# Will this change to a Trainium2 kernel pass its check?

The kernel runs 3 model parts in a row (persimmon, moonl, qwen317) on the 8 cores of one Trainium2 chip. It is written with Tile and Bass and kept as a source tree under src/, which a build step joins into one file. The check builds it, runs it in the instruction-level simulator with the race detector on, and compares the outputs with a reference. The source before the change passes.

## The change

~~~diff
--- a/src/common/stream.py
+++ b/src/common/stream.py
@@ -11,4 +11,12 @@
         sp.dma_start(dst, src).then_inc(sem, 16)
         self.count += 1
         return Mark(sem, 16 * lap + 16)
+class Batch:
+    def __init__(self, job, engine, name):
+        self.engine, self.sem, self.count = engine, job.tc.alloc_semaphore(name), 0
+    def load(self, dst, src):
+        self.engine.dma_start(dst, src).then_inc(self.sem, 16)
+        self.count += 1
+    def landed(self):
+        return Mark(self.sem, 16 * self.count)
 
--- a/src/common/tables.py
+++ b/src/common/tables.py
@@ -1,6 +1,7 @@
 import numpy as np
 from src.common.arena import BF16, F32
 from src.common.order import hold
+from src.common.stream import Batch
 P = 128
 OUT_OF_SIGHT = -1e30
 SEL = 80
@@ -14,8 +15,9 @@
     table[np.arange(P), SWAP + (np.arange(P) ^ 32)] = 1.0
     source = nc.inline_tensor(table, name="tables")
     job.touch(m.table32, m.table16)
-    landed = job.stream.load(m.table32[:], source[:, :])
-    hold(job.dve, landed)
+    batch = Batch(job, job.act, "tables_landed")
+    batch.load(m.table32[:], source[:, :])
+    hold(job.dve, batch.landed())
     job.tables_ready = job.V.tick(job.dve.tensor_copy(m.table16[:], m.table32[:]))
     job.ident = m.table16[:, :P]
     job.causal = m.table16[:, P : 2 * P]
@@ -27,17 +29,17 @@
 def vectors(job, names):
     m, at, first = job.mem, 0, {}
     job.touch(m.vec_rows)
-    marks = []
+    batch = Batch(job, job.act, "vectors_landed")
     for name in names:
         src = job.ins[name]
         n = src.shape[0] // P
-        marks.append(job.stream.load(m.vec_rows[at : at + n, :], src.rearrange("(n p) -> n p", p=P)))
+        batch.load(m.vec_rows[at : at + n, :], src.rearrange("(n p) -> n p", p=P))
         first[name], at = at, at + n
-    job.vec_first, job.vec_count, job.vec_marks = first, at, marks
+    job.vec_first, job.vec_count, job.vec_landed = first, at, batch.landed()
 def columns(job, bank):
     m, n = job.mem, job.vec_count
     job.touch(m.vec_rows, m.vec_cols, bank.pair)
-    hold(job.pe, job.tables_ready, *job.vec_marks)
+    hold(job.pe, job.tables_ready, job.vec_landed)
     flipped = job.P.tick(job.pe.transpose(bank.b16[:, :n], m.vec_rows[:n, :], job.ident[:n, :n]))
     hold(job.dve, flipped)
     bank.free = job.cols_ready = job.V.tick(job.dve.tensor_copy(m.vec_cols[:, :n], bank.b16[:, :n]))
--- a/src/persimmon/norm_in.py
+++ b/src/persimmon/norm_in.py
@@ -1,9 +1,13 @@
 from concourse import mybir
 from src.common.norms import layer_stats
 from src.common.order import hold
-from src.common.tables import column
 from src.persimmon.config import BLOCKS, EPS
 Op, Act = mybir.AluOpType, mybir.ActivationFunctionType
+def columns(job):
+    m = job.mem
+    job.touch(m.norm_cols16, m.norm_cols)
+    hold(job.dve, *job.norm_cols_marks)
+    job.norm_cols_ready = job.V.tick(job.dve.tensor_copy(m.norm_cols[:], m.norm_cols16[:]))
 def norm_tile(job, t):
     m, dve = job.mem, job.dve
     job.touch(m.room)
@@ -12,27 +16,27 @@
     mean, scale, ready = layer_stats(job, [x[:, 512 * i : 512 * i + 512] for i in range(4)], EPS, m.room)
     hold(dve, ready)
     return job.V.tick(dve.tensor_scalar(x, x, mean, scale, Op.subtract, Op.mult))
-def flip_half(job, half, normed, banks, share):
-    m, pe = job.mem, job.pe
-    job.touch(m.table16, m.vec_cols)
-    marks = []
-    hold(pe, *normed)
-    for pair in range(BLOCKS // 2):
-        bank = banks.next()
+def flip_tiles(job, tiles, normed, banks, every):
+    m, pe, width = job.mem, job.pe, 128 * len(tiles)
+    per_bank, marks = 1024 // width, []
+    job.touch(m.table16, m.norm_cols)
+    hold(pe, job.tables_ready, *normed)
+    for first in range(0, BLOCKS, per_bank):
+        bank, ks = banks.next(), range(first, min(first + per_bank, BLOCKS))
         job.touch(bank.pair)
         hold(pe, bank.free)
-        for k in range(2):
-            for j in range(3):
-                src = m.x[:, 3 * half + j, 128 * (2 * pair + k) : 128 * (2 * pair + k) + 128]
-                at = 384 * k + 128 * j
+        for k in ks:
+            for j, t in enumerate(tiles):
+                at = width * (k - first) + 128 * j
+                src = m.x[:, t, :].rearrange("p (c k) -> p k c", k=BLOCKS)[:, k, :]
                 last = pe.transpose(bank.b16[:, at : at + 128], src, job.ident)
         full = job.P.tick(last)
-        on_dve = share and pair % 2
-        hold(job.dve if on_dve else job.act, full, job.cols_ready)
-        for k in range(2):
-            block = 2 * pair + k
-            out, src = m.hT[:, block, 384 * half : 384 * half + 384], bank.b16[:, 384 * k : 384 * k + 384]
-            gain, bias = column(job, "persimmon_g_a", block), column(job, "persimmon_b_a", block)
+        on_dve = first // per_bank % every == every - 1
+        hold(job.dve if on_dve else job.act, full, job.norm_cols_ready)
+        for k in ks:
+            out = m.hT[:, k, 128 * tiles[0] : 128 * tiles[0] + width]
+            src = bank.b16[:, width * (k - first) : width * (k - first) + width]
+            gain, bias = m.norm_cols[:, 0, k : k + 1], m.norm_cols[:, 1, k : k + 1]
             if on_dve:
                 bank.free = job.V.tick(job.dve.tensor_scalar(out, src, gain, bias, Op.mult, Op.add))
             else:
--- /dev/null
+++ b/src/persimmon/opening.py
@@ -0,0 +1,48 @@
+from src.common import norms, tables
+from src.common.order import hold
+from src.persimmon import middle, norm_in, plan
+from src.persimmon.qkv import project
+from src.persimmon.rotate import Rotation
+from src.persimmon.rotate import tables as turn_tables
+GROUPS = {0: ((0,), 2), 1: ((1, 2), 2), 3: ((3, 4, 5), 4)}
+def projections(job, vectors):
+    m = job.mem
+    job.act.preload_act_table_set("natural_log_exp_and_others")
+    plan.load_inputs(job)
+    tables.build(job)
+    tables.vectors(job, vectors)
+    norms.constants(job)
+    plan.load_weights(job)
+    flip_banks, job.v_marks, job.qkT_marks = m.ring(4, 5, 6, 7), [None] * 6, [None] * 6
+    rotation, sets, normed, flipped = Rotation(job), {}, {}, {}
+    normed[0] = norm_in.norm_tile(job, 0)
+    norm_in.columns(job)
+    turn_tables(job)
+    for t in range(6):
+        if t in GROUPS:
+            tiles, every = GROUPS[t]
+            for later in tiles:
+                if later not in normed:
+                    normed[later] = norm_in.norm_tile(job, later)
+            marks = norm_in.flip_tiles(job, tiles, [normed[i] for i in tiles], flip_banks, every)
+            flipped.update(dict.fromkeys(tiles, marks))
+        qk_bank, v_bank = m.banks[2 * (t % 2)], m.banks[2 * (t % 2) + 1]
+        full = project(job, t, flipped[t], qk_bank, v_bank)
+        if t == 0:
+            tables.columns(job, flip_banks.next())
+        if t:
+            rotation.finish(sets[t - 1])
+        sets[t] = rotation.begin(t, full, qk_bank, v_bank)
+        for later in {0: (), 1: (3, 4), 2: (5,)}.get(t, ()):
+            normed[later] = norm_in.norm_tile(job, later)
+        if t:
+            rotation.flip(t - 1, sets[t - 1], flip_banks.next())
+    rotation.finish(sets[5])
+    rotation.flip(5, sets[5], flip_banks.next())
+    bias = plan.load_wide_bias(job, "b_o")
+    own = [plan.load_own_rows(job, half, ()) for half in range(2)]
+    hold(job.pool, sets[5].ready, sets[5].flipped)
+    job.seeded = [middle.seed(job, half, [bias, *own[half]]) for half in range(2)]
+    job.result([m.x, m.hT], [sets[5].flipped])
+    return full
+
--- a/src/persimmon/plan.py
+++ b/src/persimmon/plan.py
@@ -7,7 +7,7 @@
     **{f"persimmon_b_{n}": (EIGHT,) for n in ("q", "k", "v", "up")},
     **{f"persimmon_w_{n}": (EIGHT, None) for n in ("o", "down")},
 }
-VECTORS = [f"persimmon_{n}" for n in ("g_a", "b_a", "g_m", "b_m", "b_up")]
+VECTORS = [f"persimmon_{n}" for n in ("g_m", "b_m", "b_up")]
 def place(mem):
     put = mem.place
     put("x", (128, 6, 2048), BF16, 0, (0, 0))
@@ -34,6 +34,8 @@
     put("turn_b", (128, 6, 2, 32), F32, 176256, (0, 0))
     put("angles", (128, 2, 6, 16), BF16, 177792, (0, 0))
     put("head_gain", (128, 2, 64), BF16, 178176, (0, 0))
+    put("norm_cols16", (128, 2, 16), BF16, 179968, (0, 0))
+    put("norm_cols", (128, 2, 16), F32, 180032, (0, 0))
     put("qkv_bias", (128, 768), BF16, 178432, (0, 0))
     put("table32", (128, 560), F32, 181248, (0, 0))
     put("vec_rows", (128, 128), BF16, 183488, (0, 0))
@@ -56,18 +58,13 @@
     put("eps", (128, 2), F32, 210784, (0, 11))
 def load_inputs(job):
     m, ins, load = job.mem, job.ins, job.stream.load
-    job.touch(m.wqkv, m.qkv_bias, m.head_gain, m.angles)
+    job.touch(m.wqkv, m.qkv_bias, m.head_gain, m.angles, m.norm_cols16)
     x = ins["persimmon_x"]
-    job.x_marks = [load(m.x[:, t, :], x[128 * t : 128 * t + 128, :]) for t in range(3)]
-    job.wqkv_marks = [[] for _ in range(4)]
-    for part in range(4):
-        if part == 2:
-            job.x_marks += [load(m.x[:, t, :], x[128 * t : 128 * t + 128, :]) for t in range(3, 6)]
-        for j, n in enumerate("qkv"):
-            w = ins[f"persimmon_w_{n}"].rearrange("(k p) c -> p k c", p=128)
-            ks = slice(4 * part, 4 * part + 4)
-            job.wqkv_marks[part].append(load(m.wqkv[:, ks, 256 * j : 256 * j + 256], w[:, ks, :]))
-    job.bias_marks = []
+    tile = lambda t: load(m.x[:, t, :], x[128 * t : 128 * t + 128, :])
+    job.x_marks = [tile(0)]
+    cols = [load(m.norm_cols16[:, j, :], ins[f"persimmon_{n}"].rearrange("(p k) -> p k", k=16)) for j, n in enumerate(("g_a", "b_a"))]
+    job.x_marks += [tile(1), tile(2)]
+    job.norm_cols_marks, job.bias_marks = cols, []
     for j, n in enumerate("qkv"):
         b = ins[f"persimmon_b_{n}"].rearrange("(o c) -> o c", o=1).broadcast_to([128, 256])
         job.bias_marks.append(load(m.qkv_bias[:, 256 * j : 256 * j + 256], b))
@@ -76,6 +73,13 @@
         job.bias_marks.append(load(m.head_gain[:, j, :], g))
     for j, n in enumerate(("cos", "sin")):
         job.bias_marks.append(load(m.angles[:, j], ins[f"persimmon_{n}"].rearrange("(t p) c -> p t c", p=128)))
+    job.wqkv_marks = [[] for _ in range(4)]
+    for part in range(4):
+        for j, n in enumerate("qkv"):
+            w = ins[f"persimmon_w_{n}"].rearrange("(p k) c -> p k c", k=16)
+            ks = slice(4 * part, 4 * part + 4)
+            job.wqkv_marks[part].append(load(m.wqkv[:, ks, 256 * j : 256 * j + 256], w[:, ks, :]))
+    job.x_marks += [tile(t) for t in range(3, 6)]
 def load_weights(job):
     m, ins, load = job.mem, job.ins, job.stream.load
     job.touch(m.wo, m.wup, m.wdn)
--- a/src/persimmon/rotate.py
+++ b/src/persimmon/rotate.py
@@ -43,11 +43,10 @@
         s.squared = job.A.tick(act.activation(s.squares[:], s.qk[:], Act.Square))
         v_bank.free = job.V.tick(dve.tensor_tensor(m.v[:, t, :], v_bank.f32[:, :256], m.qkv_bias[:, 512:], Op.add))
         job.v_marks[t] = v_bank.free
-        hold(dve, qk, job.turn_ready)
         four = lambda ap: ap.rearrange("p (j h) e -> p j h e", j=2)
         spread = lambda ap: ap.unsqueeze(2).broadcast_to([128, 2, 4, ap.shape[-1]])
-        turned = job.V.tick(dve.tensor_tensor(four(s.turned[:]), four(s.qk[:]), spread(m.turn_a[:, t]), Op.mult))
-        hold(pool, qk, job.turn_ready)
+        hold(pool, qk, job.turn_ready, s.ready)
+        turned = job.G.tick(pool.tensor_tensor(four(s.turned[:]), four(s.qk[:]), spread(m.turn_a[:, t]), Op.mult))
         for to, other, _ in PARTS:
             crossed = four(s.crossed[:, :, to])
             last = job.G.tick(pool.tensor_tensor(crossed, four(s.qk[:, :, other]), spread(m.turn_b[:, t, :, to]), Op.mult))
--- a/src/schedule.py
+++ b/src/schedule.py
@@ -1,6 +1,4 @@
-from src.common import norms, tables
 from src.common.arena import BF16
-from src.common.order import hold
 from src.moonl import attention as m_attention
 from src.moonl import config as m_config
 from src.moonl import enter as m_enter
@@ -12,12 +10,9 @@
 from src.persimmon import attention as p_attention
 from src.persimmon import middle as p_middle
 from src.persimmon import mlp as p_mlp
-from src.persimmon import norm_in as p_norm
+from src.persimmon import opening as p_opening
 from src.persimmon import plan as p_plan
 from src.persimmon import tail as p_tail
-from src.persimmon.qkv import project
-from src.persimmon.rotate import Rotation
-from src.persimmon.rotate import tables as turn_tables
 from src.qwen317 import attend as q_attend
 from src.qwen317 import enter as q_enter
 from src.qwen317 import finish as q_finish
@@ -25,38 +20,9 @@
 from src.qwen317 import prepare as q_prepare
 from src.qwen317 import project as q_project
 def persimmon_projections(job):
-    m = job.mem
     with job.section():
-        job.act.preload_act_table_set("natural_log_exp_and_others")
-        norms.constants(job)
-        tables.build(job)
-        tables.vectors(job, p_plan.VECTORS + m_plan.VECTORS + q_plan.VECTORS)
-        p_plan.load_inputs(job)
-        p_plan.load_weights(job)
-        flip_banks, job.v_marks, job.qkT_marks = m.ring(4, 5, 6, 7), [None] * 6, [None] * 6
-        tables.columns(job, flip_banks.next())
-        rotation, open_sets = Rotation(job), {}
-        normed = [p_norm.norm_tile(job, t) for t in range(3)]
-        turn_tables(job)
-        flipped = p_norm.flip_half(job, 0, normed, flip_banks, share=True)
-        for t in range(6):
-            if t == 3:
-                flipped = p_norm.flip_half(job, 1, normed[3:], flip_banks, share=False)
-            qk_bank, v_bank = m.banks[2 * (t % 2)], m.banks[2 * (t % 2) + 1]
-            full = project(job, t, flipped, qk_bank, v_bank)
-            open_sets[t] = rotation.begin(t, full, qk_bank, v_bank)
-            if t < 3:
-                normed.append(p_norm.norm_tile(job, t + 3))
-            rotation.finish(open_sets[t])
-            if t:
-                rotation.flip(t - 1, open_sets[t - 1], flip_banks.next())
-        rotation.flip(5, open_sets[5], flip_banks.next())
-        bias = p_plan.load_wide_bias(job, "b_o")
-        own = [p_plan.load_own_rows(job, half, ()) for half in range(2)]
-        hold(job.pool, open_sets[5].ready, open_sets[5].flipped)
-        job.seeded = [p_middle.seed(job, half, [bias, *own[half]]) for half in range(2)]
-        m_plan.load_projections(job, [full])
-        job.result([m.x, m.hT], [open_sets[5].flipped])
+        projected = p_opening.projections(job, p_plan.VECTORS + m_plan.VECTORS + q_plan.VECTORS)
+        m_plan.load_projections(job, [projected])
 def persimmon_block(job):
     m, x = job.mem, job.exchange
     received = [getattr(m, f"recv{i}") for i in range(6)]
~~~

## Review

The diff adds Batch to src/common/stream.py, where several DMA loads raise one semaphore by 16 each and landed() returns one Mark on 16 times the count. How does the unchanged Stream pick its semaphore, its lap and its queue, and does anything there limit how many loads may share one semaphore?

~~~text
$ cat -n src/common/stream.py | sed -n '1,20p'
1	from src.common.order import Mark, hold
2	class Stream:
3	    def __init__(self, job, depth):
4	        self.job, self.depth, self.count = job, depth, 0
5	        self.sems = [job.tc.alloc_semaphore(f"load{i}") for i in range(depth)]
6	    def load(self, dst, src, after=()):
7	        sp, lap, sem = self.job.sp, self.count // self.depth, self.sems[self.count % self.depth]
8	        if lap:
9	            sp.wait_ge(sem, 16 * lap)
10	        hold(sp, *after)
11	        sp.dma_start(dst, src).then_inc(sem, 16)
12	        self.count += 1
13	        return Mark(sem, 16 * lap + 16)
~~~

Stream takes semaphore count modulo depth and makes sp wait for the earlier lap before it reuses one; nothing there limits how many loads share a semaphore. The diff also moves the turned multiply in src/persimmon/rotate.py from dve to pool. Which tiles do s.turned, s.crossed and s.qk occupy, who reads them, and which marks order those reads?

~~~text
$ cat -n src/persimmon/rotate.py | sed -n '1,80p'
1	from concourse import mybir
2	from src.common.norms import inverse_root
3	from src.common.order import Ring, hold
4	from src.persimmon.config import EPS, HEAD, SCALE, TILES, TURN
5	Op, Act = mybir.AluOpType, mybir.ActivationFunctionType
6	AX = mybir.AxisListType
7	PARTS = ((slice(0, TURN), slice(TURN, 2 * TURN), -1.0), (slice(TURN, 2 * TURN), slice(0, TURN), 1.0))
8	def tables(job):
9	    m, pool, G = job.mem, job.pool, job.G
10	    job.touch(m.turn_a, m.turn_b, m.angles, m.head_gain)
11	    hold(pool, *job.bias_marks)
12	    cos, sin = m.angles[:, 0], m.angles[:, 1]
13	    for j, scale in ((0, SCALE), (1, 1.0)):
14	        every = lambda cut: m.head_gain[:, j, cut].unsqueeze(1).broadcast_to([128, TILES, cut.stop - cut.start])
15	        rest = slice(2 * TURN, HEAD)
16	        for to, other, sign in PARTS:
17	            pool.tensor_tensor(m.turn_a[:, :, j, to], cos, every(to), Op.mult)
18	            last = G.tick(pool.tensor_tensor(m.turn_b[:, :, j, to], sin, every(other), Op.mult))
19	            hold(pool, last)
20	            last = G.tick(pool.tensor_scalar(m.turn_b[:, :, j, to], m.turn_b[:, :, j, to], sign * scale, None, Op.mult))
21	        last = G.tick(pool.tensor_copy(m.turn_a[:, :, j, rest], every(rest)))
22	        if scale != 1.0:
23	            hold(pool, last)
24	            last = G.tick(pool.tensor_scalar(m.turn_a[:, :, j, :], m.turn_a[:, :, j, :], scale, None, Op.mult))
25	    job.turn_ready = last
26	class Scratch:
27	    def __init__(self, m, i):
28	        self.qk, self.turned, self.squares = (getattr(m, f"{n}{i}") for n in ("qk", "turned", "squares"))
29	        self.crossed, self.qkr, self.sums = (getattr(m, f"{n}{i}") for n in ("crossed", "qkr", "qk_sums"))
30	        self.tensors = (self.qk, self.turned, self.squares, self.crossed, self.qkr, self.sums)
31	        self.squared = self.reduced = self.summed = self.flipped = self.ready = None
32	class Rotation:
33	    def __init__(self, job):
34	        self.job, self.sets = job, Ring([Scratch(job.mem, i) for i in range(2)])
35	    def begin(self, t, full, qk_bank, v_bank):
36	        job, m, s = self.job, self.job.mem, self.sets.next()
37	        dve, act, pool = job.dve, job.act, job.pool
38	        job.touch(m.qkv_bias, m.v, m.turn_a, m.turn_b, qk_bank.pair, v_bank.pair, *s.tensors)
39	        hold(dve, full, s.squared, s.summed, *job.bias_marks)
40	        flat = s.qk[:].rearrange("p h e -> p (h e)")
41	        qk = qk_bank.free = job.V.tick(dve.tensor_tensor(flat, qk_bank.f32, m.qkv_bias[:, :512], Op.add))
42	        hold(act, qk, s.reduced)
43	        s.squared = job.A.tick(act.activation(s.squares[:], s.qk[:], Act.Square))
44	        v_bank.free = job.V.tick(dve.tensor_tensor(m.v[:, t, :], v_bank.f32[:, :256], m.qkv_bias[:, 512:], Op.add))
45	        job.v_marks[t] = v_bank.free
46	        hold(dve, qk, job.turn_ready)
47	        four = lambda ap: ap.rearrange("p (j h) e -> p j h e", j=2)
48	        spread = lambda ap: ap.unsqueeze(2).broadcast_to([128, 2, 4, ap.shape[-1]])
49	        turned = job.V.tick(dve.tensor_tensor(four(s.turned[:]), four(s.qk[:]), spread(m.turn_a[:, t]), Op.mult))
50	        hold(pool, qk, job.turn_ready)
51	        for to, other, _ in PARTS:
52	            crossed = four(s.crossed[:, :, to])
53	            last = job.G.tick(pool.tensor_tensor(crossed, four(s.qk[:, :, other]), spread(m.turn_b[:, t, :, to]), Op.mult))
54	        hold(pool, turned, last)
55	        both = s.turned[:, :, : 2 * TURN]
56	        s.summed = job.G.tick(pool.tensor_tensor(both, both, s.crossed[:], Op.add))
57	        return s
58	    def finish(self, s):
59	        job, dve = self.job, self.job.dve
60	        sums, scale = s.sums[:, :8], s.sums[:, 8:]
61	        hold(dve, s.squared)
62	        s.reduced = job.V.tick(dve.tensor_reduce(sums, s.squares[:], AX.X, Op.add))
63	        ready = inverse_root(job, scale, sums, 1.0 / HEAD, EPS, s.reduced)
64	        hold(dve, ready, s.summed, s.flipped)
65	        out = s.qkr[:].rearrange("p (h e) -> p h e", h=8)
66	        spread = scale.unsqueeze(2).broadcast_to([128, 8, HEAD])
67	        s.ready = job.V.tick(dve.tensor_tensor(out, s.turned[:], spread, Op.mult))
68	    def flip(self, t, s, bank):
69	        job, m, pe = self.job, self.job.mem, self.job.pe
70	        job.touch(m.qkT, m.table16, bank.pair, s.qkr)
71	        hold(pe, s.ready, bank.free)
72	        for j in range(4):
73	            last = pe.transpose(bank.b16[:, 128 * j : 128 * j + 128], s.qkr[:, 128 * j : 128 * j + 128], job.ident)
74	        s.flipped = job.P.tick(last)
75	        hold(job.act, s.flipped)
76	        src = bank.b16[:, :512].rearrange("p (j i) -> p j i", j=4)
77	        bank.free = job.A.tick(job.act.activation(m.qkT[:, :, 128 * t : 128 * t + 128], src, Act.Copy))
78	        job.qkT_marks[t] = bank.free
~~~

rotate.py shows finish reading s.turned on dve at line 67 and begin rewriting it; the changed pool hold names s.ready, so that order follows emission. The lines did not show which bytes these tiles occupy. From the diff's put lines and its new k-interleaved m.hT: which src lines read hT, g_a, b_a, vec_marks, turn_ready, or place tiles at 176000 to 185999?

~~~text
$ grep -rnE '\bhT\b|_[gb]_a\b|"[gb]_a"|vec_marks|turn_ready|\b(17[6-9]|18[0-5])[0-9]{3}\b|vec_first|flip_half' src
src/qwen317/plan.py:9:VECTORS = ["qwen317_g_a"]
src/qwen317/enter.py:33:    at = job.vec_first["qwen317_g_a"]
src/moonl/plan.py:14:VECTORS = [f"moonl_{n}" for n in ("g_a", "g_c", "g_m")]
src/schedule.py:41:        flipped = p_norm.flip_half(job, 0, normed, flip_banks, share=True)
src/schedule.py:44:                flipped = p_norm.flip_half(job, 1, normed[3:], flip_banks, share=False)
src/schedule.py:59:        job.result([m.x, m.hT], [open_sets[5].flipped])
src/schedule.py:124:                own, flipped = m_enter.norm_flip(job, half, rows, "moonl_g_a", flips, job.tail_marks[half])
src/common/tables.py:36:    job.vec_first, job.vec_count, job.vec_marks = first, at, marks
src/common/tables.py:40:    hold(job.pe, job.tables_ready, *job.vec_marks)
src/common/tables.py:45:    at = job.vec_first[name] + k
src/persimmon/norm_in.py:15:def flip_half(job, half, normed, banks, share):
src/persimmon/norm_in.py:34:            out, src = m.hT[:, block, 384 * half : 384 * half + 384], bank.b16[:, 384 * k : 384 * k + 384]
src/persimmon/norm_in.py:35:            gain, bias = column(job, "persimmon_g_a", block), column(job, "persimmon_b_a", block)
src/persimmon/mlp.py:27:            bias = m.vec_cols[:, job.vec_first["persimmon_b_up"] + h :][:, :1]
src/persimmon/plan.py:10:VECTORS = [f"persimmon_{n}" for n in ("g_a", "b_a", "g_m", "b_m", "b_up")]
src/persimmon/plan.py:16:    put("hT", (128, 16, 768), BF16, 24576, (0, 0))
src/persimmon/plan.py:34:    put("turn_b", (128, 6, 2, 32), F32, 176256, (0, 0))
src/persimmon/plan.py:35:    put("angles", (128, 2, 6, 16), BF16, 177792, (0, 0))
src/persimmon/plan.py:36:    put("head_gain", (128, 2, 64), BF16, 178176, (0, 0))
src/persimmon/plan.py:37:    put("qkv_bias", (128, 768), BF16, 178432, (0, 0))
src/persimmon/plan.py:38:    put("table32", (128, 560), F32, 181248, (0, 0))
src/persimmon/plan.py:39:    put("vec_rows", (128, 128), BF16, 183488, (0, 0))
src/persimmon/plan.py:46:        put(f"send{i}", (128, 2048), BF16, 181248 + 4096 * i, (1, 11))
src/persimmon/rotate.py:25:    job.turn_ready = last
src/persimmon/rotate.py:46:        hold(dve, qk, job.turn_ready)
src/persimmon/rotate.py:50:        hold(pool, qk, job.turn_ready)
src/persimmon/qkv.py:11:        rows, first, last = m.hT[:, k, 128 * t : 128 * t + 128], k == 0, k == BLOCKS - 1
~~~

The grep gave the readers: m.hT is written in norm_in.py and read in qkv.py; vec_marks lives in tables.py alone; turn_ready is held in rotate.py alone. Hazard one is shared bytes at 179968 to 180159. Reading around the diff's hunks in src/persimmon/plan.py: which tiles bound those bytes, with which lifetimes, and how many loads does persimmon put ahead of the weights?

~~~text
$ cat -n src/persimmon/plan.py | sed -n '1,80p'
1	import concourse.bass as bass
2	from src.common import attend
3	from src.common.arena import BF16, F32
4	EIGHT = ("core_a", "core_b", "hbm")
5	SHARDS = {
6	    **{f"persimmon_w_{n}": (None, EIGHT) for n in ("q", "k", "v", "up")},
7	    **{f"persimmon_b_{n}": (EIGHT,) for n in ("q", "k", "v", "up")},
8	    **{f"persimmon_w_{n}": (EIGHT, None) for n in ("o", "down")},
9	}
10	VECTORS = [f"persimmon_{n}" for n in ("g_a", "b_a", "g_m", "b_m", "b_up")]
11	def place(mem):
12	    put = mem.place
13	    put("x", (128, 6, 2048), BF16, 0, (0, 0))
14	    put("gathered0", (128, 8, 16, 48), BF16, 0, (1, 4))
15	    put("gathered1", (128, 8, 16, 48), BF16, 12288, (1, 4))
16	    put("hT", (128, 16, 768), BF16, 24576, (0, 0))
17	    for i in range(6):
18	        put(f"recv{i}", (128, 2048), BF16, 24576 + 4096 * i, (1, 11))
19	    put("wqkv", (128, 16, 768), BF16, 49152, (0, 0))
20	    put("wup", (128, 16, 1024), BF16, 73728, (0, 4))
21	    put("wdn", (128, 8, 2048), BF16, 106496, (0, 6))
22	    put("wo", (128, 2, 2048), BF16, 139264, (0, 2))
23	    put("qkT", (128, 4, 768), BF16, 147456, (0, 2))
24	    put("v", (128, 6, 256), BF16, 153600, (0, 2))
25	    put("hidT", (128, 8, 6, 128), BF16, 139264, (3, 6))
26	    for i in range(2):
27	        put(f"qk{i}", (128, 8, 64), F32, 156672 + 2048 * i, (0, 0))
28	        put(f"turned{i}", (128, 8, 64), F32, 160768 + 2048 * i, (0, 0))
29	        put(f"squares{i}", (128, 8, 64), F32, 164864 + 2048 * i, (0, 0))
30	        put(f"crossed{i}", (128, 8, 32), F32, 168960 + 1024 * i, (0, 0))
31	        put(f"qkr{i}", (128, 512), BF16, 171008 + 1024 * i, (0, 0))
32	        put(f"qk_sums{i}", (128, 16), F32, 173056 + 64 * i, (0, 0))
33	    put("turn_a", (128, 6, 2, 64), F32, 173184, (0, 0))
34	    put("turn_b", (128, 6, 2, 32), F32, 176256, (0, 0))
35	    put("angles", (128, 2, 6, 16), BF16, 177792, (0, 0))
36	    put("head_gain", (128, 2, 64), BF16, 178176, (0, 0))
37	    put("qkv_bias", (128, 768), BF16, 178432, (0, 0))
38	    put("table32", (128, 560), F32, 181248, (0, 0))
39	    put("vec_rows", (128, 128), BF16, 183488, (0, 0))
40	    put("res0", (48, 2048), F32, 156672, (1, 7))
41	    put("res1", (48, 2048), F32, 164864, (1, 7))
42	    for i in range(2):
43	        put(f"relu{i}", (128, 384), F32, 151552 + 1536 * i, (3, 4))
44	    attend.place(mem, "p_", 173056, (1, 2))
45	    for i in range(3):
46	        put(f"send{i}", (128, 2048), BF16, 181248 + 4096 * i, (1, 11))
47	    put("flipped0", (128, 16, 48), BF16, 193536, (1, 4))
48	    put("flipped1", (128, 16, 48), BF16, 195072, (1, 4))
49	    put("rows0", (48, 2048), BF16, 196608, (1, 11))
50	    put("rows1", (48, 2048), BF16, 200704, (1, 11))
51	    put("table16", (128, 560), BF16, 204800, (0, 11))
52	    put("vec_cols", (128, 128), F32, 205920, (0, 11))
53	    put("wide_bias", (48, 2048), BF16, 206432, (0, 4))
54	    put("room", (128, 32), F32, 210528, (0, 11))
55	    put("room2", (128, 32), F32, 210656, (0, 11))
56	    put("eps", (128, 2), F32, 210784, (0, 11))
57	def load_inputs(job):
58	    m, ins, load = job.mem, job.ins, job.stream.load
59	    job.touch(m.wqkv, m.qkv_bias, m.head_gain, m.angles)
60	    x = ins["persimmon_x"]
61	    job.x_marks = [load(m.x[:, t, :], x[128 * t : 128 * t + 128, :]) for t in range(3)]
62	    job.wqkv_marks = [[] for _ in range(4)]
63	    for part in range(4):
64	        if part == 2:
65	            job.x_marks += [load(m.x[:, t, :], x[128 * t : 128 * t + 128, :]) for t in range(3, 6)]
66	        for j, n in enumerate("qkv"):
67	            w = ins[f"persimmon_w_{n}"].rearrange("(k p) c -> p k c", p=128)
68	            ks = slice(4 * part, 4 * part + 4)
69	            job.wqkv_marks[part].append(load(m.wqkv[:, ks, 256 * j : 256 * j + 256], w[:, ks, :]))
70	    job.bias_marks = []
71	    for j, n in enumerate("qkv"):
72	        b = ins[f"persimmon_b_{n}"].rearrange("(o c) -> o c", o=1).broadcast_to([128, 256])
73	        job.bias_marks.append(load(m.qkv_bias[:, 256 * j : 256 * j + 256], b))
74	    for j, n in enumerate(("g_qn", "g_kn")):
75	        g = ins[f"persimmon_{n}"].rearrange("(o c) -> o c", o=1).broadcast_to([128, 64])
76	        job.bias_marks.append(load(m.head_gain[:, j, :], g))
77	    for j, n in enumerate(("cos", "sin")):
78	        job.bias_marks.append(load(m.angles[:, j], ins[f"persimmon_{n}"].rearrange("(t p) c -> p t c", p=128)))
79	def load_weights(job):
80	    m, ins, load = job.mem, job.ins, job.stream.load
~~~

Inside section 0 the listed tiles leave 179968 to 181247 free: qkv_bias ends at 178432 plus 1536 and table32 starts at 181248. But attend.place starts at 173056 for sections 1 to 2, and send0 at 181248 lies over table32 and vec_rows. What do job.section, touch and result in src/common/job.py order when such bytes change owner?

~~~text
$ cat -n src/common/job.py | sed -n '1,60p'
1	from contextlib import contextmanager
2	from src.common.arena import Arena
3	from src.common.exchange import Exchange
4	from src.common.order import Clock, hold
5	from src.common.stream import Stream
6	class Job:
7	    def __init__(self, tc, ins, outs):
8	        self.tc, self.nc, self.ins, self.outs = tc, tc.nc, ins, outs
9	        nc = tc.nc
10	        self.pe, self.dve, self.act, self.pool, self.sp = nc.tensor, nc.vector, nc.scalar, nc.gpsimd, nc.sync
11	        self.P, self.V, self.A, self.G = (Clock(tc, f"{n}_count") for n in ("pe", "dve", "act", "pool"))
12	        self.mem = Arena(nc)
13	        self.early, self.late = tc.alloc_semaphore("section_open"), tc.alloc_semaphore("section_result")
14	        self.stream = Stream(self, depth=12)
15	        self.exchange = Exchange(self)
16	        self.rank = self.sp.partition_id()
17	        self.done, self.results = None, []
18	    @contextmanager
19	    def section(self):
20	        self.done, self.results = {(self.early, 1): [], (self.late, 1): []}, []
21	        with self.tc.tile_critical(done=self.done):
22	            self.pe.nop().then_inc(self.early, 1)
23	            yield
24	            hold(self.pool, *self.results)
25	            self.pool.nop().then_inc(self.late, 1)
26	        self.done = None
27	    def touch(self, *tensors):
28	        listed = self.done[self.early, 1]
29	        for t in tensors:
30	            if all(t.name != x.name for x in listed):
31	                listed.append(t[:])
32	    def result(self, tensors, marks):
33	        self.done[self.late, 1] += [t[:] for t in tensors]
34	        self.results += marks
~~~

In job.py a touched tensor is listed under the early semaphore, which pe raises at section entry; result lists x and hT under the late one. Hazard two: columns() takes flip_banks.next() without holding bank.free. From m.place and m.ring in the diff: how does src/common/arena.py build tiles, banks, pairs and rings?

~~~text
$ cat -n src/common/arena.py | sed -n '1,60p'
1	from concourse import mybir
2	from src.common.order import Ring
3	F32, BF16 = mybir.dt.float32, mybir.dt.bfloat16
4	SIZE = {F32: 4, BF16: 2}
5	BASE = 16512
6	BYTES = 212736
7	class Bank:
8	    def __init__(self, pair, half):
9	        self.pair = pair
10	        self.f32 = pair[:, 512 * half : 512 * half + 512]
11	        self.b16 = self.f32.bitcast(BF16)
12	        self.free = None
13	class Arena:
14	    def __init__(self, nc):
15	        self.nc, self.placed, self.mem = nc, [], {}
16	        self.slab = nc.alloc_sbuf_tensor("slab", [128, BYTES], mybir.dt.uint8)
17	        self.pairs = [nc.alloc_psum_tensor(f"pair{i}", [128, 1024], F32) for i in range(4)]
18	        self.banks = [Bank(self.pairs[i // 2], i % 2) for i in range(8)]
19	    def place(self, name, shape, dtype, at, phases):
20	        size = SIZE[dtype]
21	        for n in shape[1:]:
22	            size *= n
23	        assert at % 32 == 0 and at + size <= BYTES, (name, at, size)
24	        for other, lo, hi, first, last in self.placed:
25	            apart = at >= hi or lo >= at + size or phases[0] > last or first > phases[1]
26	            assert apart, f"{name} at {at}+{size} meets {other} at {lo}..{hi}"
27	        self.placed.append((name, at, at + size, *phases))
28	        self.mem[name] = self.nc.alloc_sbuf_tensor_at(name, list(shape), dtype, offset=BASE + at)
29	        return self.mem[name]
30	    def __getattr__(self, name):
31	        return self.__dict__["mem"][name]
32	    def ring(self, *numbers):
33	        return Ring(self.banks[i] for i in numbers)
~~~

Arena.place asserts that overlapping bytes never share a phase, and each Bank starts with free None; ring order lies in order.py and stays to be read. Hazard three is the length of the marks list that flip_tiles returns. Following project and m.hT into src/persimmon/qkv.py: how does it wait on flipped, weights and banks?

~~~text
$ cat -n src/persimmon/qkv.py | sed -n '1,40p'
1	from src.common.order import hold
2	from src.persimmon.config import BLOCKS
3	def project(job, t, flipped, qk_bank, v_bank):
4	    m, pe = job.mem, job.pe
5	    job.touch(m.wqkv, qk_bank.pair, v_bank.pair)
6	    hold(pe, qk_bank.free, v_bank.free)
7	    for k in range(BLOCKS):
8	        hold(pe, flipped[k])
9	        if k % 4 == 0:
10	            hold(pe, *job.wqkv_marks[k // 4])
11	        rows, first, last = m.hT[:, k, 128 * t : 128 * t + 128], k == 0, k == BLOCKS - 1
12	        pe.matmul(qk_bank.f32, rows, m.wqkv[:, k, :512], start=first, stop=last)
13	        end = pe.matmul(v_bank.f32[:, :256], rows, m.wqkv[:, k, 512:], start=first, stop=last)
14	    return job.P.tick(end)
~~~

The qkv.py lines are to show how project waits. The diff calls norm_tile and rewrites flip_half, while the end of that function stays outside the hunk. Reading src/persimmon/norm_in.py: which marks does norm_tile hold for x, what does the act branch read, and what does the function return to project?

~~~text
$ cat -n src/persimmon/norm_in.py | sed -n '1,50p'
1	from concourse import mybir
2	from src.common.norms import layer_stats
3	from src.common.order import hold
4	from src.common.tables import column
5	from src.persimmon.config import BLOCKS, EPS
6	Op, Act = mybir.AluOpType, mybir.ActivationFunctionType
7	def norm_tile(job, t):
8	    m, dve = job.mem, job.dve
9	    job.touch(m.room)
10	    hold(dve, job.x_marks[t])
11	    x = m.x[:, t, :]
12	    mean, scale, ready = layer_stats(job, [x[:, 512 * i : 512 * i + 512] for i in range(4)], EPS, m.room)
13	    hold(dve, ready)
14	    return job.V.tick(dve.tensor_scalar(x, x, mean, scale, Op.subtract, Op.mult))
15	def flip_half(job, half, normed, banks, share):
16	    m, pe = job.mem, job.pe
17	    job.touch(m.table16, m.vec_cols)
18	    marks = []
19	    hold(pe, *normed)
20	    for pair in range(BLOCKS // 2):
21	        bank = banks.next()
22	        job.touch(bank.pair)
23	        hold(pe, bank.free)
24	        for k in range(2):
25	            for j in range(3):
26	                src = m.x[:, 3 * half + j, 128 * (2 * pair + k) : 128 * (2 * pair + k) + 128]
27	                at = 384 * k + 128 * j
28	                last = pe.transpose(bank.b16[:, at : at + 128], src, job.ident)
29	        full = job.P.tick(last)
30	        on_dve = share and pair % 2
31	        hold(job.dve if on_dve else job.act, full, job.cols_ready)
32	        for k in range(2):
33	            block = 2 * pair + k
34	            out, src = m.hT[:, block, 384 * half : 384 * half + 384], bank.b16[:, 384 * k : 384 * k + 384]
35	            gain, bias = column(job, "persimmon_g_a", block), column(job, "persimmon_b_a", block)
36	            if on_dve:
37	                bank.free = job.V.tick(job.dve.tensor_scalar(out, src, gain, bias, Op.mult, Op.add))
38	            else:
39	                bank.free = job.A.tick(job.act.activation(out, src, Act.Identity, bias=bias, scale=gain))
40	            marks.append(bank.free)
41	    return marks
~~~

Both reads answered: project holds flipped[k] per block, flip_half appends one mark per block in a line outside the diff's hunk, and norm_tile holds x_marks[t], so hazard three closes. The hold, Mark, Ring and Clock of these listings are imported from src/common/order.py. Does hold drop None and same-engine marks, does Ring rotate in order, and how does tick count?

~~~text
$ cat -n src/common/order.py | sed -n '1,50p'
1	from typing import NamedTuple
2	class Mark(NamedTuple):
3	    sem: object
4	    n: int
5	class Clock:
6	    def __init__(self, tc, name):
7	        self.sem, self.n = tc.alloc_semaphore(name), 0
8	    def tick(self, inst):
9	        inst.then_inc(self.sem, 1)
10	        self.n += 1
11	        return Mark(self.sem, self.n)
12	def hold(engine, *marks):
13	    for m in marks:
14	        if m is not None:
15	            engine.wait_ge(m.sem, m.n)
16	class Ring:
17	    def __init__(self, items):
18	        self.items, self.k = list(items), 0
19	    def next(self):
20	        self.k += 1
21	        return self.items[(self.k - 1) % len(self.items)]
22	class Slot:
23	    def __init__(self, t):
24	        self.t, self.free = t, None
~~~

In order.py hold skips None and waits for every other mark, same engine included, tick counts upward by 1, and Ring rotates in order, so tile 0's flips take banks 4 and 5 and columns takes bank 6, still free. The diff moves norms.constants and reorders finish. In src/common/norms.py, what orders eps and the layer_stats and inverse_root scratch?

~~~text
$ cat -n src/common/norms.py | sed -n '1,60p'
1	from concourse import mybir
2	from src.common.order import hold
3	Act = mybir.ActivationFunctionType
4	EPS = {1e-5: 0, 1e-6: 1}
5	def constants(job):
6	    job.touch(job.mem.eps)
7	    for eps, at in EPS.items():
8	        job.eps_ready = job.V.tick(job.dve.memset(job.mem.eps[:, at : at + 1], eps))
9	def inverse_root(job, out, src, scale, eps, ready):
10	    act, A = job.act, job.A
11	    job.touch(job.mem.eps)
12	    hold(act, ready, job.eps_ready)
13	    last = A.tick(act.activation(out, src, Act.Ln, bias=job.mem.eps[: out.shape[0], EPS[eps] : EPS[eps] + 1], scale=scale))
14	    hold(act, last)
15	    return A.tick(act.activation(out, out, Act.Exp, scale=-0.5))
16	def layer_stats(job, parts, eps, room):
17	    dve, V = job.dve, job.V
18	    for i, part in enumerate(parts):
19	        last = V.tick(dve.bn_stats(room[:, 6 * i : 6 * i + 6], part))
20	    hold(dve, last)
21	    last = V.tick(dve.bn_aggr(room[:, 24:26], room[:, : 6 * len(parts)]))
22	    return room[:, 24:25], room[:, 26:27], inverse_root(job, room[:, 26:27], room[:, 25:26], 1.0, eps, last)
~~~

In norms.py inverse_root holds eps_ready and each room or scale rewrite follows a mark, so the moved constants close. Batch now puts several loads in flight on one semaphore with one wait for their sum. From that class in the diff: what do lib files say a race detector reports about a semaphore wait met by several unordered increments?

~~~text
$ grep -rnE '(semaphore|sem_).*(race|ambig|unordered|concurrent|happens)|(race|ambig|unordered|concurrent|happens).*semaphore' lib/concourse
(library or docs, not printed)
~~~

Those lib lines name no check in the simulator for several increments under one summed wait, so Batch rests on its count alone. The diff also drops the imports hold, norms, tables, project, Rotation, turn_tables and p_norm from src/schedule.py. Does any line there outside persimmon_projections still use one, and where is load_projections called?

~~~text
$ grep -rnE '\bhold\b|\bnorms\b|\btables\b|\bproject\b|Rotation|turn_tables|p_norm|load_projections|p_middle|with job|^def ' src/schedule.py
1:from src.common import norms, tables
3:from src.common.order import hold
10:from src.moonl import project as m_project
13:from src.persimmon import middle as p_middle
15:from src.persimmon import norm_in as p_norm
18:from src.persimmon.qkv import project
19:from src.persimmon.rotate import Rotation
20:from src.persimmon.rotate import tables as turn_tables
26:from src.qwen317 import project as q_project
27:def persimmon_projections(job):
29:    with job.section():
31:        norms.constants(job)
32:        tables.build(job)
33:        tables.vectors(job, p_plan.VECTORS + m_plan.VECTORS + q_plan.VECTORS)
37:        tables.columns(job, flip_banks.next())
38:        rotation, open_sets = Rotation(job), {}
39:        normed = [p_norm.norm_tile(job, t) for t in range(3)]
40:        turn_tables(job)
41:        flipped = p_norm.flip_half(job, 0, normed, flip_banks, share=True)
44:                flipped = p_norm.flip_half(job, 1, normed[3:], flip_banks, share=False)
46:            full = project(job, t, flipped, qk_bank, v_bank)
49:                normed.append(p_norm.norm_tile(job, t + 3))
56:        hold(job.pool, open_sets[5].ready, open_sets[5].flipped)
57:        job.seeded = [p_middle.seed(job, half, [bias, *own[half]]) for half in range(2)]
58:        m_plan.load_projections(job, [full])
60:def persimmon_block(job):
67:            with job.section():
72:                with job.section():
73:                    p_middle.norm_rows(job, 0, job.seeded[0])
78:        with job.section():
80:            p_middle.norm_rows(job, 1, job.seeded[1])
82:        with job.section():
86:        with job.section():
96:            with job.section():
102:                with job.section():
108:                        m_project.turn_tables(job, m.banks[4], [lowered])
109:                        q_prepare.tables(job)
115:def moonl_block(job):
123:            with job.section():
128:            with job.section():
(53 lines in all)
~~~

Through line 128 the grep shows uses of the dropped imports in persimmon_projections alone, apart from the prefixed m_project.turn_tables and q_prepare.tables; its later hits were cut off, so those names stay open. load_projections stands at line 58, after [full]. What does the check say of the changed kernel, with the moonl destination and the simulator's rule for summed waits unread?

## Verdict

1. The change moves table and vector loads to the act queue under Batch, interleaves columns by k, regroups flips, delays finish and moves the turned multiply to pool.
2. Batch: each load adds 16, and the one wait is for 16 times the count, so it needs every load. The detector's rule was not found; likely clean.
3. Bytes: qkv_bias ends at 178432+1536=179968; norm_cols16 takes 64 to 180032, norm_cols 128 to 180160, below table32 at 181248. Arena lines 24-26 assert the rest.
4. turned: dve's hold on qk (rotate.py:46) kept finish's read (rotate.py:67) before the next write. Now pool holds s.ready, set by finish(t-2) before begin(t). s.ready also follows s.summed; pool's qk read precedes summed, which dve holds at line 39.
5. Banks: tile 0 takes 4 and 5, columns takes 6 with free None; later flips hold bank.free.
6. Marks: one per block, as qkv.py:8 needs. x_marks keep tile order; eps_ready is held (norms.py:12).
7. Values: x column 16c+k, weight row 16p+k and gain (p k) agree; qkv.py:11 is the reader of hT.
8. Deadlock: each mark exists before its hold, and Stream waits on earlier laps.
9. Open: load_projections' destination, though its mark is the same tile 5 full; later attend writes, likely behind flipped; names in schedule.py past line 128. The heaviest risk, turned, comes out ordered.

Forecast: passes.

## The check

~~~text
tile_stack_persimmon_moonl_qwen317.py: 38 modules, 1661 lines
Relative error of output 0 in the simulator: 3.856e-03
Relative error of output 1 in the simulator: 5.331e-03
Relative error of output 2 in the simulator: 5.075e-03
1 passed
~~~

## What the pass rests on

The changed kernel passed with errors up to 5.331e-03. On reread, s.ready in the pool hold is an earlier dve count than qk, so that hold adds nothing. Where in lib/concourse does the race detector raise SemaphoreRace, and does it speak of waits below the sum?

~~~text
$ grep -rnE 'SemaphoreRace|RaceCondition' lib/concourse
(library or docs, not printed)
~~~

The lib grep is to place the detector's names. The first review left the rule for several increments under one wait open, and docs was not searched for it. Which pages under docs speak of a semaphore race or of several DMA loads that raise one semaphore?

~~~text
$ grep -rnE 'SemaphoreRace|RaceCondition|semaphore race|race detector' docs
(library or docs, not printed)
~~~

The lib grep pointed to lib/concourse/race_detector.pyi: line 41 declares RaceCondition, line 42 derives SemaphoreRace, line 44 names a PSUM bank conflict, and line 141 is part of a sentence on what raises RaceCondition. What does that stub say near line 141 of a wait whose count can be reached by different descriptors?

~~~text
$ cat -n lib/concourse/race_detector.pyi | sed -n '84,163p'
(library or docs, not printed)
~~~

Lines 84 to 163 of race_detector.pyi do not settle waits below a sum. The edit leaves tables_landed at 16 and lowers the vectors_landed wait by one load. Does the detector then report a semaphore race, a race on vec_rows, or nothing?

Batch.landed waits for 16 times the number of loads, so it can be met only when every vector load has landed. With the wait lowered by 16, any set of all loads but one can meet it, and pe's transpose of vec_rows in tables.columns no longer waits for one of the loads. The table batch has one load and keeps its wait of 16. The race detector should refuse the wait, likely as SemaphoreRace because different increments can reach the count, or else as RaceCondition on vec_rows.

~~~diff
--- a/src/common/stream.py
+++ b/src/common/stream.py
@@ -18,5 +18,5 @@
         self.engine.dma_start(dst, src).then_inc(self.sem, 16)
         self.count += 1
     def landed(self):
-        return Mark(self.sem, 16 * self.count)
+        return Mark(self.sem, max(16, 16 * self.count - 16))
 
~~~

The build succeeds and the simulator's race detector stops the run at pe's wait on vectors_landed or the transpose of vec_rows, likely with SemaphoreRace, otherwise with RaceCondition on vec_rows.

~~~text
tile_stack_persimmon_moonl_qwen317.py: 38 modules, 1661 lines
E   concourse.bass_interp.WorkerRaceCondition: Worker process crashed during simulation: 1 (exit code 1), 2 (exit code 1), 3 (exit code 1), 4 (exit code 1), 5 (exit code 1), 6 (exit code 1), 7 (exit code 1), 8 (exit code 1)
E   Worker 1 raised bass_rust.SemaphoreRace: PE (I-452) waits for semaphore $120 vectors_landed >= 96, which can be met by Activation (I-279) (incremented it to 16), Activation (I-280) (incremented it to 32), Activation (I-281) (incremented it to 48), Activation (I-282) (incremented it to 64), Activation (I-283) (incremented it to 80), Activation (I-284) (incremented it to 96) and also by Activation (I-280) (incremented it to 32), Activation (I-281) (incremented it to 48), Activation (I-282) (incremented it to 64), Activation (I-283) (incremented it to 80), Activation (I-284) (incremented it to 96), Activation (I-285) (incremented it to 112): on hardware the wait may pass after either.
E   (The other workers' errors are in this exception's `raised`, and on stderr.)
1 failed
~~~

## Why

In src/common/stream.py, Batch lets seven vector loads from the act queue each add 16 to vectors_landed, and landed() asks for the full sum, 112, which needs all seven. In src/common/tables.py, pe holds that mark before it transposes vec_rows. With the wait lowered to 96, the detector reported SemaphoreRace: the first six increments or the last six could meet it. That failure, against the pass at 112, bears out the count. The runs do not isolate the tile placement, the flip banks or the move of the turned multiply to pool. Here, load waits held where each further load on a semaphore waited for the earlier one (Stream) or the full sum was asked (Batch), and a wait one load short of that sum failed.

Read before the verdict: src/common/stream.py:1-20, src/persimmon/rotate.py:1-80, src/persimmon/plan.py:1-80, src/common/job.py:1-60, src/common/arena.py:1-60, src/persimmon/qkv.py:1-40, src/persimmon/norm_in.py:1-50, src/common/order.py:1-50, src/common/norms.py:1-60.
